# Will this change to a Trainium2 kernel pass its check?

The kernel runs 3 model parts in a row (persimmon, moonl, qwen317) on the 8 cores of one Trainium2 chip. It is written with Tile and Bass and kept as a source tree under src/, which a build step joins into one file. The check builds it, runs it in the instruction-level simulator with the race detector on, and compares the outputs with a reference. The source before the change passes.

## The change

~~~diff
--- a/src/moonl/enter.py
+++ b/src/moonl/enter.py
@@ -5,10 +5,11 @@
 from src.common.tables import column
 from src.moonl.config import BLOCKS, EPS, LATENT, LATENT_BLOCKS, WIDTH, rows
 Op, Act = mybir.AluOpType, mybir.ActivationFunctionType
-def norm_flip(job, half, src, gain, banks, wait):
+def norm_flip(job, half, src, gain, banks, wait, normed):
     m, n = job.mem, rows(half)
-    out, normed, room = getattr(m, f"own{half}"), m.normed2[:n, :], m.room3
-    job.touch(m.normed2, room)
+    out, room = getattr(m, f"own{half}"), m.room3
+    job.touch(normed, room)
+    normed = normed[:n, :]
     hold(job.act, *wait, job.normed2_read)
     squared = job.A.tick(job.act.activation(normed, src, Act.Square, accum_out=room[:n, 0:1]))
     scaled = inverse_root(job, room[:n, 1:2], room[:n, 0:1], 1.0 / WIDTH, EPS, squared)
--- a/src/moonl/middle.py
+++ b/src/moonl/middle.py
@@ -9,7 +9,7 @@
     job.touch(x, res)
     hold(job.dve, *job.tail_marks[half])
     marks, read = fold(job, received, n, WIDTH, fold_banks, x[:n, :], res[:])
-    out, flipped = norm_flip(job, half, res[:], "moonl_g_m", flip_banks, marks)
+    out, flipped = norm_flip(job, half, res[:], "moonl_g_m", flip_banks, marks, m.middle_normed)
     job.result([out, *(getattr(m, f"recv{t}") for t in HALVES[half])], [*flipped, read])
     return out
 
--- a/src/moonl/plan.py
+++ b/src/moonl/plan.py
@@ -36,9 +36,10 @@
     put("ownlat0", (128, 4, 48), BF16, 194688, (5, 10))
     put("own1", (128, 12, 32), BF16, 195072, (5, 10))
     put("ownlat1", (128, 4, 32), BF16, 195840, (5, 10))
-    put("normed2", (48, 1536), BF16, 130048, (7, 10))
+    put("entry_normed", (48, 1536), BF16, 156672, (6, 7))
+    put("middle_normed", (48, 1536), BF16, 130048, (8, 10))
     put("lat32", (48, 128), F32, 104448, (5, 7))
-    put("latn", (48, 512), BF16, 133120, (7, 7))
+    put("latn", (48, 512), BF16, 104960, (5, 7))
     put("room3", (128, 8), F32, 210816, (5, 11))
     put("own_angles", (48, 2, 2, 32), BF16, 210848, (1, 7))
     put("angles2", (128, 2, 5, 32), BF16, 211104, (1, 7))
--- a/src/persimmon/plan.py
+++ b/src/persimmon/plan.py
@@ -40,7 +40,7 @@
     put("qkv_bias", (128, 768), BF16, 178432, (0, 0))
     put("table32", (128, 560), F32, 181248, (0, 0))
     put("vec_rows", (128, 128), BF16, 183488, (0, 0))
-    put("res0", (48, 2048), F32, 156672, (1, 7))
+    put("res0", (48, 2048), F32, 156672, (1, 5))
     put("res1", (48, 2048), F32, 164864, (1, 7))
     for i in range(2):
         put(f"relu{i}", (128, 384), F32, 151552 + 1536 * i, (3, 4))
--- a/src/schedule.py
+++ b/src/schedule.py
@@ -19,16 +19,19 @@
 from src.qwen317 import plan as q_plan
 from src.qwen317 import prepare as q_prepare
 from src.qwen317 import project as q_project
-def persimmon_projections(job):
+def numbered(m, name, numbers):
+    return [getattr(m, f"{name}{i}") for i in numbers]
+def sender(job):
+    return lambda tile: getattr(job.mem, f"send{tile % 3}")
+def persimmon_opening(job):
     with job.section():
         projected, job.own_rows = p_opening.projections(job, p_plan.VECTORS + m_plan.VECTORS + q_plan.VECTORS)
         m_plan.load_projections(job, [projected])
-def persimmon_block(job):
-    m, x = job.mem, job.exchange
-    received = [getattr(m, f"recv{i}") for i in range(6)]
+def persimmon_attention_up(job):
+    m, x = job.mem, job.exchange
+    received = numbered(m, "recv", range(6))
     with x.block([*(r[:] for r in received), m.gathered0[:], m.gathered1[:]], sends=8):
-        attention = p_attention.begin(job)
-        steps = attention.tiles(range(6), lambda t: getattr(m, f"send{t % 3}"))
+        steps = p_attention.begin(job).tiles(range(6), sender(job))
         for t in range(6):
             with job.section():
                 _, rows, copies = next(steps)
@@ -38,8 +41,7 @@
                 with job.section():
                     p_middle.norm_rows(job, 0, job.own_rows[0])
                 x.gather(m.gathered0[:], m.flipped0[:])
-        for _ in steps:
-            raise AssertionError("attention has steps left")
+        assert next(steps, None) is None
         up = p_mlp.Up(job)
         with job.section():
             up.blocks(0, range(0, 4))
@@ -52,104 +54,128 @@
             m_plan.load_gate_up(job, [raised])
             m_plan.load_attention(job, [raised])
             m_attention.silence_copy(job)
+    job.up_ready = up.ready
+def enter_moonl(job, half):
+    m = job.mem
+    rows = getattr(m, f"rows{half}")
+    with job.section():
+        ready = p_tail.rows_out(job, half, m.ring(6, 7))[-1:]
+        job.tail_marks[half] = ready
+        own_x = rows[: m_config.rows(half), : m_config.WIDTH]
+        own, flipped = m_enter.norm_flip(job, half, own_x, "moonl_g_a", (m.banks[4], m.banks[5]), ready, m.entry_normed)
+        job.result([own], flipped)
+    job.exchange.gather(getattr(m, f"tokens{half}")[:], own[:])
+    return own, flipped
+def latent_moonl(job, half, own, flipped):
+    m = job.mem
+    with job.section():
+        job.touch(own)
+        lat, mark = m_enter.latent(job, half, own, flipped, m.banks[6], m.banks[7])
+        job.result([lat], [mark])
+    job.exchange.gather(getattr(m, f"latent{half}")[:], lat[:])
+def persimmon_down_moonl_entry(job):
+    m, x = job.mem, job.exchange
+    received = numbered(m, "recv", range(6))
+    gathers = [m.tokens0, m.tokens1, m.latent0, m.latent1]
+    job.tail_marks, job.normed2_read, job.latn_read = [None, None], None, None
+    with x.block([*(r[:] for r in received), *(g[:] for g in gathers)], sends=10):
+        banks = m.ring(0, 1, 2, 3)
+        for t in range(6):
+            rows = sender(job)(t)
+            with job.section():
+                copies, lowered = p_mlp.down(job, t, rows, banks, (job.up_ready, *job.wdn_marks))
+                job.result([rows], copies)
+            x.scatter(received[t][:], rows[:])
+            if t == 3:
+                entered = enter_moonl(job, 0)
+            if t == 4:
+                latent_moonl(job, 0, *entered)
+        projection = m_project.Projection(job)
+        with job.section():
+            m_plan.load_down(job, [lowered])
+            q_plan.load_keys(job, [lowered])
+            m_project.turn_tables(job, m.banks[4], [lowered])
+            job.result([m.tokens0], [projection.queries(0)])
+        entered = enter_moonl(job, 1)
+        with job.section():
+            job.result([m.latent0], projection.keys_values(0))
+        latent_moonl(job, 1, *entered)
+    return projection
+def moonl_attention(job, projection):
+    m, x = job.mem, job.exchange
+    received = numbered(m, "recv", range(5))
+    narrow = lambda t: t[:, : m_config.WIDTH]
+    attention = m_attention.begin(job, projection.marks)
+    with x.block([r[:] for r in received[:3]], sends=3):
+        steps = attention.tiles(m_config.HALVES[0], sender(job))
+        for t in m_config.HALVES[0]:
+            with job.section():
+                _, rows, copies = next(steps)
+                job.result([rows], copies)
+            x.scatter(narrow(received[t]), narrow(rows))
+        assert next(steps, None) is None
+    with job.section():
+        read = projection.queries(1)
+        full, moved = projection.keys_values(1)
+        job.result([m.tokens1, m.latent1], [read, full, moved])
+        q_plan.load_weights(job, [full])
+        q_plan.load_small(job, [full])
+        q_prepare.tables(job)
     y0 = [job.nc.dram_tensor(f"y0_rows{half}", [8, 48, 2048], BF16) for half in range(2)]
-    with x.block([*(r[:] for r in received), *(y[:, :, :] for y in y0)], sends=8):
-        banks, job.tail_marks = m.ring(0, 1, 2, 3), []
-        for t in range(6):
-            rows = getattr(m, f"send{t % 3}")
-            with job.section():
-                copies, lowered = p_mlp.down(job, t, rows, banks, (up.ready, *job.wdn_marks))
-                job.result([rows], copies)
-            x.scatter(received[t][:], rows[:])
-            if t in (4, 5):
-                half = t - 4
+    buffers = [*(r[:] for r in received[3:]), m.tokens0[:], m.tokens1[:], *(y[:, :, :] for y in y0)]
+    with x.block(buffers, sends=6):
+        steps = attention.tiles(m_config.HALVES[1], sender(job))
+        for t in m_config.HALVES[1]:
+            with job.section():
+                _, rows, copies = next(steps)
+                job.result([rows], copies)
+            x.scatter(narrow(received[t]), narrow(rows))
+            if t == 3:
                 with job.section():
-                    job.tail_marks.append(p_tail.rows_out(job, half, m.ring(6, 7))[-1:])
-                    if half:
-                        m_plan.load_down(job, [lowered])
-                        q_plan.load_keys(job, [lowered])
-                        q_plan.load_small(job, [lowered])
-                        m_project.turn_tables(job, m.banks[4], [lowered])
-                        q_prepare.tables(job)
-                        job.key_marks = [None] * 8
-                        q_prepare.flip_keys(job, range(16), m.ring(4, 5))
-                x.gather_rows(y0[half][:, :, :], getattr(m, f"rows{half}")[:])
-    for half in range(2):
-        p_tail.store(job, half, y0[half])
-def moonl_block(job):
-    m, x = job.mem, job.exchange
-    tokens, latents = [m.tokens0, m.tokens1], [m.latent0, m.latent1]
-    job.normed2_read = job.latn_read = None
-    flips = (m.banks[4], m.banks[5])
-    with x.block([t[:] for t in tokens + latents], sends=4):
+                    own = m_middle.norm_rows(job, 0, m.ring(7, 4), (m.banks[4], m.banks[5]))
+                x.gather(m.tokens0[:], own[:])
+        assert next(steps, None) is None
+        with job.section():
+            own = m_middle.norm_rows(job, 1, m.ring(7, 4), (m.banks[4], m.banks[5]))
+        x.gather(m.tokens1[:], own[:])
+        with job.section():
+            q_prepare.clear(job, [attention.read])
+            job.key_marks = [None] * 8
+            q_prepare.flip_keys(job, range(16), m.ring(0, 1, 2, 3))
+        gate_up = m_mlp.GateUp(job)
+        job.act.preload_act_table_set("silu_and_others")
         for half in range(2):
-            rows = getattr(m, f"rows{half}")[: m_config.rows(half), : m_config.WIDTH]
-            with job.section():
-                own, flipped = m_enter.norm_flip(job, half, rows, "moonl_g_a", flips, job.tail_marks[half])
-                job.touch(getattr(m, f"rows{half}"))
-                job.result([own], flipped)
-            x.gather(tokens[half][:], own[:])
-            with job.section():
-                job.touch(own)
-                lat, mark = m_enter.latent(job, half, own, flipped, m.banks[6], m.banks[7])
-                job.result([lat], [mark])
-            x.gather(latents[half][:], lat[:])
-        with job.section():
-            projection = m_project.Projection(job)
-            for half in range(2):
-                read = projection.queries(half)
-                full, moved = projection.keys_values(half)
-                job.result([tokens[half], latents[half]], [read, full, moved])
-            job.projected = full
-    received = [getattr(m, f"recv{i}") for i in range(6)]
-    with x.block([*(r[:] for r in received[:5]), *(t[:] for t in tokens)], sends=7):
-        attention = m_attention.begin(job, projection.marks)
-        steps = attention.tiles(range(5), lambda t: getattr(m, f"send{t % 3}"))
-        for t in range(5):
-            with job.section():
-                if t == 0:
-                    q_plan.load_weights(job, [job.projected])
-                _, rows, copies = next(steps)
-                job.result([rows], copies)
-            x.scatter(received[t][:, : m_config.WIDTH], rows[:, : m_config.WIDTH])
-            if t >= 3:
-                with job.section():
-                    own = m_middle.norm_rows(job, t - 3, m.ring(7, 4), flips)
-                x.gather(tokens[t - 3][:], own[:])
-        for _ in steps:
-            raise AssertionError("attention has steps left")
-        job.act.preload_act_table_set("silu_and_others")
-        gate_up = m_mlp.GateUp(job)
-        for half in range(2):
-            with job.section():
-                if half == 0:
-                    q_prepare.clear(job, [attention.read])
+            with job.section():
                 full = gate_up.blocks(half, range(m_config.HIDDEN_BLOCKS))
-                job.result([tokens[half]], [full])
-        job.gated = full
+                job.result([getattr(m, f"tokens{half}")], [full])
+            x.gather_rows(y0[half][:, :, :], getattr(m, f"rows{half}")[:])
+    with job.section():
+        q_plan.load_values(job, [full])
+    return gate_up, y0
+def moonl_down(job, gate_up):
+    m, x = job.mem, job.exchange
+    received = numbered(m, "recv", range(6))
+    narrow = lambda t: t[:, : m_config.WIDTH]
     y1 = [job.nc.dram_tensor(f"y1_rows{half}", [8, m_config.rows(half), m_config.WIDTH], BF16) for half in range(2)]
-    outs = [*(r[:] for r in received[:5]), received[5][:, : m_config.WIDTH], *(y[:, :, :] for y in y1)]
-    with x.block(outs, sends=8):
+    buffers = [*(r[:] for r in received[:5]), narrow(received[5]), *(y[:, :, :] for y in y1)]
+    with x.block(buffers, sends=8):
         banks = m.ring(0, 1, 2, 3)
         for t in (3, 4, 0, 1, 2):
-            rows = getattr(m, f"send{t % 3}")
-            with job.section():
-                if t == 3:
-                    q_plan.load_values(job, [job.gated])
+            rows = sender(job)(t)
+            with job.section():
                 copies, _ = m_mlp.down(job, t, rows, banks, gate_up.ready)
                 job.result([rows], copies)
-            x.scatter(received[t][:, : m_config.WIDTH], rows[:, : m_config.WIDTH])
-            if t in (4, 2):
-                half = 1 if t == 4 else 0
+            x.scatter(narrow(received[t]), narrow(rows))
+            if t in (1, 2):
+                half = 1 if t == 1 else 0
                 own = getattr(m, f"rows{half}")
                 with job.section():
                     m_tail.rows_out(job, half, m.ring(6, 7))
                 if half:
-                    x.stack_rows(received[5][:, : m_config.WIDTH], own[16:32, : m_config.WIDTH])
+                    x.stack_rows(narrow(received[5]), own[16:32, : m_config.WIDTH])
                 x.gather_rows(y1[half][:, :, :], own[: m_config.rows(half), : m_config.WIDTH])
-    for half in range(2):
-        m_tail.store(job, half, y1[half])
-def qwen317_block(job):
+    return y1
+def qwen317(job):
     m, x = job.mem, job.exchange
     banks, flip_bank = m.ring(0, 1, 2, 3), m.banks[4]
     with x.block([m.recv0[:]], sends=1):
@@ -172,8 +198,14 @@
     m_plan.place(job.mem)
     q_plan.place(job.mem)
     with job.tc.manual_schedule():
-        persimmon_projections(job)
-        persimmon_block(job)
-        moonl_block(job)
-        qwen317_block(job)
+        persimmon_opening(job)
+        persimmon_attention_up(job)
+        projection = persimmon_down_moonl_entry(job)
+        gate_up, y0 = moonl_attention(job, projection)
+        y1 = moonl_down(job, gate_up)
+        for half in range(2):
+            p_tail.store(job, half, y0[half])
+        qwen317(job)
+        for half in range(2):
+            m_tail.store(job, half, y1[half])
 
~~~

## Review

The diff moves the scratch of norm_flip to entry_normed and middle_normed, moves latn to 104960, and shortens res0. Starting from the hunk in src/moonl/plan.py: which offsets and phase ranges do the neighbouring tiles have, and which of them share bytes with the three moved tiles?

~~~text
$ cat -n src/moonl/plan.py | sed -n '1,80p'
1	import concourse.bass as bass
2	import numpy as np
3	from src.common import attend
4	from src.common.arena import BF16, F32
5	EIGHT, FOUR = ("core_a", "core_b", "hbm"), ("core_a", "core_b")
6	SHARDS = {
7	    "moonl_w_q": (None, FOUR),
8	    "moonl_w_lift": (None, FOUR),
9	    "moonl_w_o": (FOUR, None),
10	    "moonl_w_gate": (None, EIGHT),
11	    "moonl_w_up": (None, EIGHT),
12	    "moonl_w_down": (EIGHT, None),
13	}
14	VECTORS = [f"moonl_{n}" for n in ("g_a", "g_c", "g_m")]
15	def place(mem):
16	    put = mem.place
17	    put("tokens0", (128, 8, 12, 48), BF16, 0, (5, 9))
18	    put("tokens1", (128, 8, 12, 32), BF16, 9216, (5, 9))
19	    put("latent0", (128, 8, 4, 48), BF16, 15360, (5, 7))
20	    put("latent1", (128, 8, 4, 32), BF16, 18432, (5, 7))
21	    put("v2", (128, 5, 256), BF16, 20480, (7, 8))
22	    put("krT", (128, 5, 128), BF16, 23040, (7, 8))
23	    put("wq2", (128, 12, 384), BF16, 49152, (1, 7))
24	    put("wkv", (128, 12, 448), BF16, 58368, (1, 7))
25	    put("wlift", (128, 3, 512), BF16, 69120, (1, 7))
26	    put("wgu", (128, 12, 1024), BF16, 73728, (5, 9))
27	    put("wo2", (128, 2, 1536), BF16, 98304, (5, 8))
28	    put("wdn2", (128, 4, 1536), BF16, 139264, (7, 10))
29	    put("qnT", (128, 2, 5, 128), BF16, 151552, (7, 8))
30	    put("knT", (128, 2, 5, 128), BF16, 154112, (7, 8))
31	    put("hid2T", (128, 4, 5, 128), BF16, 151552, (9, 10))
32	    put("res20", (48, 1536), F32, 156672, (8, 11))
33	    put("res21", (32, 1536), F32, 164864, (8, 11))
34	    attend.place(mem, "m_", 173056, (8, 8))
35	    put("own0", (128, 12, 48), BF16, 193536, (5, 10))
36	    put("ownlat0", (128, 4, 48), BF16, 194688, (5, 10))
37	    put("own1", (128, 12, 32), BF16, 195072, (5, 10))
38	    put("ownlat1", (128, 4, 32), BF16, 195840, (5, 10))
39	    put("normed2", (48, 1536), BF16, 130048, (7, 10))
40	    put("lat32", (48, 128), F32, 104448, (5, 7))
41	    put("latn", (48, 512), BF16, 133120, (7, 7))
42	    put("room3", (128, 8), F32, 210816, (5, 11))
43	    put("own_angles", (48, 2, 2, 32), BF16, 210848, (1, 7))
44	    put("angles2", (128, 2, 5, 32), BF16, 211104, (1, 7))
45	    put("odd_flag", (128, 1), F32, 211744, (0, 8))
46	    put("qrT", (128, 5, 128), BF16, 122880, (7, 8))
47	    put("wide_angles", (128, 5, 128), BF16, 176896, (7, 7))
48	    put("latp", (128, 3, 5, 128), BF16, 173056, (7, 7))
49	    put("qt", (128, 384), F32, 135424, (7, 7))
50	    put("qx", (128, 384), F32, 136960, (7, 7))
51	    put("qraw", (128, 384), BF16, 138496, (7, 7))
52	    for i in range(2):
53	        put(f"turn2_{i}", (128, 5, 128), F32, 124160 + 2560 * i, (7, 7))
54	        put(f"silu{i}", (128, 384), F32, 134144 + 1536 * i, (9, 9))
55	def load_projections(job, after):
56	    m, ins, load = job.mem, job.ins, job.stream.load
57	    job.touch(m.wq2, m.wkv, m.wlift, m.angles2, m.own_angles, m.odd_flag)
58	    odd = job.rank % 2
59	    by_block = lambda name: ins[f"moonl_{name}"].rearrange("(k p) c -> p k c", p=128)
60	    job.wkv_mark = load(m.wkv[:], by_block("w_kv"), after)
61	    job.wq2_marks = []
62	    for h in range(2):
63	        for first, width, at in ((0, 128, 128 * h), (128, 64, 256 + 64 * h)):
64	            src = by_block("w_q")[:, :, bass.ds(odd * 192 + (192 * h + first), width)]
65	            job.wq2_marks.append(load(m.wq2[:, :, at : at + width], src, after))
66	    job.wlift_mark = load(m.wlift[:], by_block("w_lift")[:, :, bass.ds(odd * 256, 512)], after)
67	    job.angle2_marks = []
68	    for j, n in enumerate(("cos", "sin")):
69	        src = ins[f"moonl_{n}"]
70	        job.angle2_marks.append(load(m.angles2[:, j], src.rearrange("(t p) c -> p t c", p=128)))
71	        for t in range(5):
72	            half, at = t // 3, 16 * (t % 3)
73	            own = src[bass.ds(job.rank * 16 + 128 * t, 16), :]
74	            job.angle2_marks.append(load(m.own_angles[at : at + 16, half, j, :], own))
75	    flags = job.nc.inline_tensor(np.repeat(np.array([[1.0], [0.0]], np.float32), 128, axis=1), name="odd_flags")
76	    job.flag_mark = load(m.odd_flag[:], flags[bass.ds(odd, 1), :].rearrange("o p -> p o"))
77	def load_attention(job, after):
78	    m, odd = job.mem, job.rank % 2
79	    job.touch(m.wo2)
80	    wo = job.ins["moonl_w_o"][bass.ds(odd * 128, 256), :].rearrange("(k p) c -> p k c", p=128)
~~~

The diff puts entry_normed at 156672, the first byte of res0 in the diff, with res20 there from phase 8; knT ends at 154112 plus 2*5*128*2, which is 156672. From the res0 hunk: where are res0, normed, latn, touch and the place rule used in src/?

~~~text
$ grep -rnE 'res0|res\{|normed2|_normed|\blatn\b|latn_read|def touch|def place\b|tail_marks|def result|def section' src
src/qwen317/plan.py:10:def place(mem):
src/moonl/plan.py:15:def place(mem):
src/moonl/plan.py:39:    put("normed2", (48, 1536), BF16, 130048, (7, 10))
src/moonl/plan.py:41:    put("latn", (48, 512), BF16, 133120, (7, 7))
src/moonl/enter.py:10:    out, normed, room = getattr(m, f"own{half}"), m.normed2[:n, :], m.room3
src/moonl/enter.py:11:    job.touch(m.normed2, room)
src/moonl/enter.py:12:    hold(job.act, *wait, job.normed2_read)
src/moonl/enter.py:17:    marks, job.normed2_read = flip_rows(job, normed, n, BLOCKS, banks, out, gain, None, (ready,))
src/moonl/enter.py:21:    out, lat, room, spin = getattr(m, f"ownlat{half}"), m.latn, m.room3, m.lat32
src/moonl/enter.py:27:    hold(act, full, job.latn_read)
src/moonl/enter.py:45:    job.latn_read = job.P.tick(last)
src/moonl/enter.py:46:    hold(act, job.latn_read)
src/moonl/middle.py:10:    hold(job.dve, *job.tail_marks[half])
src/schedule.py:57:        banks, job.tail_marks = m.ring(0, 1, 2, 3), []
src/schedule.py:67:                    job.tail_marks.append(p_tail.rows_out(job, half, m.ring(6, 7))[-1:])
src/schedule.py:82:    job.normed2_read = job.latn_read = None
src/schedule.py:88:                own, flipped = m_enter.norm_flip(job, half, rows, "moonl_g_a", flips, job.tail_marks[half])
src/common/arena.py:19:    def place(self, name, shape, dtype, at, phases):
src/common/job.py:19:    def section(self):
src/common/job.py:27:    def touch(self, *tensors):
src/common/job.py:32:    def result(self, tensors, marks):
src/common/attend.py:6:def place(mem, prefix, at, phases):
src/persimmon/tail.py:7:    rows, res = getattr(m, f"rows{half}"), getattr(m, f"res{half}")
src/persimmon/plan.py:11:def place(mem):
src/persimmon/plan.py:29:        put(f"squares{i}", (128, 8, 64), F32, 164864 + 2048 * i, (0, 0))
src/persimmon/plan.py:43:    put("res0", (48, 2048), F32, 156672, (1, 7))
src/build.py:181:    def place(name):
~~~

The grep shows a tile res{half} named by an f-string in src/persimmon/tail.py line 7, and norm_flip and latent are in src/moonl/enter.py. From that list: in lines 1 to 60 of enter.py, what orders each write of normed and latn?

~~~text
$ cat -n src/moonl/enter.py | sed -n '1,60p'
1	from concourse import mybir
2	from src.common.flip import flip_rows
3	from src.common.norms import inverse_root
4	from src.common.order import hold
5	from src.common.tables import column
6	from src.moonl.config import BLOCKS, EPS, LATENT, LATENT_BLOCKS, WIDTH, rows
7	Op, Act = mybir.AluOpType, mybir.ActivationFunctionType
8	def norm_flip(job, half, src, gain, banks, wait):
9	    m, n = job.mem, rows(half)
10	    out, normed, room = getattr(m, f"own{half}"), m.normed2[:n, :], m.room3
11	    job.touch(m.normed2, room)
12	    hold(job.act, *wait, job.normed2_read)
13	    squared = job.A.tick(job.act.activation(normed, src, Act.Square, accum_out=room[:n, 0:1]))
14	    scaled = inverse_root(job, room[:n, 1:2], room[:n, 0:1], 1.0 / WIDTH, EPS, squared)
15	    hold(job.dve, scaled)
16	    ready = job.V.tick(job.dve.tensor_scalar(normed, src, room[:n, 1:2], None, Op.mult))
17	    marks, job.normed2_read = flip_rows(job, normed, n, BLOCKS, banks, out, gain, None, (ready,))
18	    return out, marks
19	def latent(job, half, own, flipped, bank, flip_bank):
20	    m, n, pe, act, dve = job.mem, rows(half), job.pe, job.act, job.dve
21	    out, lat, room, spin = getattr(m, f"ownlat{half}"), m.latn, m.room3, m.lat32
22	    job.touch(m.wkv, lat, room, spin, m.own_angles, m.table16, m.vec_cols, bank.pair, flip_bank.pair)
23	    hold(pe, *flipped, job.wkv_mark, bank.free)
24	    for k in range(BLOCKS):
25	        last = pe.matmul(bank.f32[:n, :448], own[:, k, :], m.wkv[:, k, :], start=k == 0, stop=k == BLOCKS - 1)
26	    full = job.P.tick(last)
27	    hold(act, full, job.latn_read)
28	    squared = job.A.tick(act.activation(lat[:n, :LATENT], bank.f32[:n, :LATENT], Act.Square, accum_out=room[:n, 2:3]))
29	    scaled = inverse_root(job, room[:n, 3:4], room[:n, 2:3], 1.0 / LATENT, EPS, squared)
30	    hold(dve, scaled, *job.angle2_marks)
31	    dve.tensor_scalar(lat[:n, :LATENT], bank.f32[:n, :LATENT], room[:n, 3:4], None, Op.mult)
32	    cos, sin = m.own_angles[:n, half, 0, :], m.own_angles[:n, half, 1, :]
33	    lo, hi = bank.f32[:n, LATENT : LATENT + 32], bank.f32[:n, LATENT + 32 : LATENT + 64]
34	    for i, (a, b) in enumerate(((lo, cos), (hi, sin), (hi, cos), (lo, sin))):
35	        bank.free = job.V.tick(dve.tensor_tensor(spin[:n, 32 * i : 32 * i + 32], a, b, Op.mult))
36	    hold(dve, bank.free)
37	    for copy in range(2):
38	        at = LATENT + 64 * copy
39	        dve.tensor_tensor(lat[:n, at : at + 32], spin[:n, 0:32], spin[:n, 32:64], Op.subtract)
40	        ready = job.V.tick(dve.tensor_tensor(lat[:n, at + 32 : at + 64], spin[:n, 64:96], spin[:n, 96:128], Op.add))
41	    hold(pe, ready, flip_bank.free)
42	    for k in range(LATENT_BLOCKS + 1):
43	        piece = flip_bank.b16[:, n * k : n * k + n]
44	        last = pe.transpose(piece, lat[:n, 128 * k : 128 * k + 128], job.ident[:n, :n])
45	    job.latn_read = job.P.tick(last)
46	    hold(act, job.latn_read)
47	    for k in range(LATENT_BLOCKS):
48	        act.activation(out[:, k, :], flip_bank.b16[:, n * k : n * k + n], Act.Copy, scale=column(job, "moonl_g_c", k))
49	    flip_bank.free = job.A.tick(act.activation(out[:, 3, :], flip_bank.b16[:, 3 * n : 4 * n], Act.Copy))
50	    return out, flip_bank.free
~~~

The grep pointed to src/persimmon/plan.py line 43 for res0 and line 11 for its place function. From the shortened res0 range: which persimmon tiles of the same offsets as entry_normed, latn and middle_normed live on into phases 5 to 7?

~~~text
$ cat -n src/persimmon/plan.py | sed -n '8,62p'
8	    **{f"persimmon_w_{n}": (EIGHT, None) for n in ("o", "down")},
9	}
10	VECTORS = [f"persimmon_{n}" for n in ("g_m", "b_m", "b_up")]
11	def place(mem):
12	    put = mem.place
13	    put("x", (128, 6, 2048), BF16, 0, (0, 0))
14	    put("gathered0", (128, 8, 16, 48), BF16, 0, (1, 4))
15	    put("gathered1", (128, 8, 16, 48), BF16, 12288, (1, 4))
16	    put("hT", (128, 16, 768), BF16, 24576, (0, 0))
17	    for i in range(6):
18	        put(f"recv{i}", (128, 2048), BF16, 24576 + 4096 * i, (1, 11))
19	    put("wqkv", (128, 3, 16, 256), BF16, 49152, (0, 0))
20	    put("wup", (128, 16, 1024), BF16, 73728, (0, 4))
21	    put("wdn", (128, 8, 2048), BF16, 106496, (0, 6))
22	    put("wo", (128, 2, 2048), BF16, 139264, (0, 2))
23	    put("qkT", (128, 4, 768), BF16, 147456, (0, 2))
24	    put("v", (128, 6, 256), BF16, 153600, (0, 2))
25	    put("hidT", (128, 8, 6, 128), BF16, 139264, (3, 6))
26	    for i in range(2):
27	        put(f"qk{i}", (128, 8, 64), F32, 156672 + 2048 * i, (0, 0))
28	        put(f"turned{i}", (128, 8, 64), F32, 160768 + 2048 * i, (0, 0))
29	        put(f"squares{i}", (128, 8, 64), F32, 164864 + 2048 * i, (0, 0))
30	        put(f"crossed{i}", (128, 8, 32), F32, 168960 + 1024 * i, (0, 0))
31	        put(f"qkr{i}", (128, 512), BF16, 171008 + 1024 * i, (0, 0))
32	        put(f"qk_sums{i}", (128, 16), F32, 173056 + 64 * i, (0, 0))
33	    put("turn_a", (128, 6, 2, 64), F32, 173184, (0, 0))
34	    put("turn_b", (128, 6, 2, 32), F32, 176256, (0, 0))
35	    put("angles", (128, 2, 6, 16), BF16, 177792, (0, 0))
36	    put("head_gain", (128, 2, 64), F32, 183744, (0, 0))
37	    put("small_rows", (1, 896), BF16, 184256, (0, 0))
38	    put("norm_cols16", (128, 2, 16), BF16, 179968, (0, 0))
39	    put("norm_cols", (128, 2, 16), F32, 180032, (0, 0))
40	    put("qkv_bias", (128, 768), BF16, 178432, (0, 0))
41	    put("table32", (128, 560), F32, 181248, (0, 0))
42	    put("vec_rows", (128, 128), BF16, 183488, (0, 0))
43	    put("res0", (48, 2048), F32, 156672, (1, 7))
44	    put("res1", (48, 2048), F32, 164864, (1, 7))
45	    for i in range(2):
46	        put(f"relu{i}", (128, 384), F32, 151552 + 1536 * i, (3, 4))
47	    attend.place(mem, "p_", 173056, (1, 2))
48	    for i in range(3):
49	        put(f"send{i}", (128, 2048), BF16, 181248 + 4096 * i, (1, 11))
50	    put("flipped0", (128, 16, 48), BF16, 193536, (1, 4))
51	    put("flipped1", (128, 16, 48), BF16, 195072, (1, 4))
52	    put("rows0", (48, 2048), BF16, 196608, (1, 11))
53	    put("rows1", (48, 2048), BF16, 200704, (1, 11))
54	    put("table16", (128, 560), BF16, 204800, (0, 11))
55	    put("vec_cols", (128, 128), F32, 205920, (0, 11))
56	    put("bias_rows", (33, 2048), BF16, 206432, (0, 7))
57	    put("ones", (33, 128), BF16, 211776, (0, 7))
58	    put("room", (128, 32), F32, 210528, (0, 11))
59	    put("room2", (128, 32), F32, 210656, (0, 11))
60	    put("eps", (128, 2), F32, 210784, (0, 11))
61	def load_inputs(job):
62	    m, ins, load = job.mem, job.ins, job.stream.load
~~~

Those lines show normed guarded by wait and normed2_read, latn by latn_read, and hidT, wdn and res1 in persimmon/plan.py as the persimmon tiles still placed in phase 6 near the moved ones. From the touch call in norm_flip and the result calls of its callers in the diff: what does src/common/job.py make touch, result and section order?

~~~text
$ cat -n src/common/job.py | sed -n '1,75p'
1	from contextlib import contextmanager
2	from src.common.arena import Arena
3	from src.common.exchange import Exchange
4	from src.common.order import Clock, hold
5	from src.common.stream import Stream
6	class Job:
7	    def __init__(self, tc, ins, outs):
8	        self.tc, self.nc, self.ins, self.outs = tc, tc.nc, ins, outs
9	        nc = tc.nc
10	        self.pe, self.dve, self.act, self.pool, self.sp = nc.tensor, nc.vector, nc.scalar, nc.gpsimd, nc.sync
11	        self.P, self.V, self.A, self.G = (Clock(tc, f"{n}_count") for n in ("pe", "dve", "act", "pool"))
12	        self.mem = Arena(nc)
13	        self.early, self.late = tc.alloc_semaphore("section_open"), tc.alloc_semaphore("section_result")
14	        self.stream = Stream(self, depth=12)
15	        self.exchange = Exchange(self)
16	        self.rank = self.sp.partition_id()
17	        self.done, self.results = None, []
18	    @contextmanager
19	    def section(self):
20	        self.done, self.results = {(self.early, 1): [], (self.late, 1): []}, []
21	        with self.tc.tile_critical(done=self.done):
22	            self.pe.nop().then_inc(self.early, 1)
23	            yield
24	            hold(self.pool, *self.results)
25	            self.pool.nop().then_inc(self.late, 1)
26	        self.done = None
27	    def touch(self, *tensors):
28	        listed = self.done[self.early, 1]
29	        for t in tensors:
30	            if all(t.name != x.name for x in listed):
31	                listed.append(t[:])
32	    def result(self, tensors, marks):
33	        self.done[self.late, 1] += [t[:] for t in tensors]
34	        self.results += marks
~~~

job.py lines 20 to 34 show that touch lists tensors under the section's opening nop on the tensor engine and result lists them under a gpsimd nop that holds for the marks. From line 2 and the place calls: does Arena enforce phase ranges, and how does it place two tiles on the same bytes, such as res0 and entry_normed?

~~~text
$ cat -n src/common/arena.py | sed -n '1,70p'
1	from concourse import mybir
2	from src.common.order import Ring
3	F32, BF16 = mybir.dt.float32, mybir.dt.bfloat16
4	SIZE = {F32: 4, BF16: 2}
5	BASE = 16512
6	BYTES = 212736
7	class Bank:
8	    def __init__(self, pair, half):
9	        self.pair = pair
10	        self.f32 = pair[:, 512 * half : 512 * half + 512]
11	        self.b16 = self.f32.bitcast(BF16)
12	        self.free = None
13	class Arena:
14	    def __init__(self, nc):
15	        self.nc, self.placed, self.mem = nc, [], {}
16	        self.slab = nc.alloc_sbuf_tensor("slab", [128, BYTES], mybir.dt.uint8)
17	        self.pairs = [nc.alloc_psum_tensor(f"pair{i}", [128, 1024], F32) for i in range(4)]
18	        self.banks = [Bank(self.pairs[i // 2], i % 2) for i in range(8)]
19	    def place(self, name, shape, dtype, at, phases):
20	        size = SIZE[dtype]
21	        for n in shape[1:]:
22	            size *= n
23	        assert at % 32 == 0 and at + size <= BYTES, (name, at, size)
24	        for other, lo, hi, first, last in self.placed:
25	            apart = at >= hi or lo >= at + size or phases[0] > last or first > phases[1]
26	            assert apart, f"{name} at {at}+{size} meets {other} at {lo}..{hi}"
27	        self.placed.append((name, at, at + size, *phases))
28	        self.mem[name] = self.nc.alloc_sbuf_tensor_at(name, list(shape), dtype, offset=BASE + at)
29	        return self.mem[name]
30	    def __getattr__(self, name):
31	        return self.__dict__["mem"][name]
32	    def ring(self, *numbers):
33	        return Ring(self.banks[i] for i in numbers)
~~~

arena.py lines 24 to 26 show that overlap is refused where phase ranges meet, and otherwise two names may share raw bytes. The earlier grep put a res0 access at line 7 of src/persimmon/tail.py: what does rows_out do with res there, and which marks does it return?

~~~text
$ cat -n src/persimmon/tail.py | sed -n '1,50p'
1	from src.common.fold import fold
2	from src.common.order import hold
3	from src.persimmon.config import HALVES, TILES, WIDTH
4	ROWS = 48
5	def rows_out(job, half, banks):
6	    m = job.mem
7	    rows, res = getattr(m, f"rows{half}"), getattr(m, f"res{half}")
8	    received = [getattr(m, f"recv{t}") for t in HALVES[half]]
9	    job.touch(res, m.ones, m.bias_rows)
10	    hold(job.pe, job.bias_row_marks[1], job.ones_ready)
11	    bias = m.ones[32:33, :], m.bias_rows[32:33, :]
12	    marks, read = fold(job, received, ROWS, WIDTH, banks, res, rows, bias)
13	    job.result([rows, *received], [*marks, read])
14	    return marks
15	def store(job, half, source):
16	    out = job.outs[0].rearrange("(t r i) d -> r t i d", t=TILES, r=8)
17	    for j, t in enumerate(HALVES[half]):
18	        job.sp.dma_start(out[:, t], source[:, 16 * j : 16 * j + 16, :])
~~~

tail.py lines 12 to 14 return fold's marks after work on res, and plan.py line 20 puts latn's new bytes 104960 to 105984 inside wup, which ends at 73728 plus 128-row width 16*1024*2, 106496. From the dropped wait names in the diff: where are the flip and product helpers, and which marks, banks and holds do they use?

~~~text
$ grep -rnE '^def |^class |^    def |normed2_read|\.free\b|hold\(' src/common
src/common/flip.py:5:def flip_rows(job, src, rows, blocks, banks, out, gain, bias=None, wait=()):
src/common/flip.py:8:    hold(pe, *wait)
src/common/flip.py:12:        hold(pe, bank.free)
src/common/flip.py:16:        hold(job.dve if which else job.act, full)
src/common/flip.py:26:        bank.free = (job.V if which else job.A).tick(last)
src/common/flip.py:27:        marks.append(bank.free)
src/common/products.py:4:def partial_sums(job, banks, rows, blocks, weights, width, out, wait=(), tokens=128):
src/common/products.py:6:    hold(pe, *wait)
src/common/products.py:10:        hold(pe, bank.free)
src/common/products.py:15:            hold(job.dve, full)
src/common/products.py:16:            bank.free = job.V.tick(job.dve.tensor_copy(out[:, cut], bank.f32[:tokens, :]))
src/common/products.py:18:            hold(job.act, full)
src/common/products.py:19:            bank.free = job.A.tick(job.act.activation(out[:, cut], bank.f32[:tokens, :], Act.Copy))
src/common/products.py:20:        marks.append(bank.free)
src/common/arena.py:7:class Bank:
src/common/arena.py:8:    def __init__(self, pair, half):
src/common/arena.py:12:        self.free = None
src/common/arena.py:13:class Arena:
src/common/arena.py:14:    def __init__(self, nc):
src/common/arena.py:19:    def place(self, name, shape, dtype, at, phases):
src/common/arena.py:30:    def __getattr__(self, name):
src/common/arena.py:32:    def ring(self, *numbers):
src/common/stream.py:2:class Stream:
src/common/stream.py:3:    def __init__(self, job, depth):
src/common/stream.py:6:    def load(self, dst, src, after=()):
src/common/stream.py:10:        hold(sp, *after)
src/common/stream.py:14:class Batch:
src/common/stream.py:15:    def __init__(self, job, engine, name):
src/common/stream.py:17:    def load(self, dst, src):
src/common/stream.py:20:    def landed(self):
src/common/tables.py:9:def build(job):
src/common/tables.py:20:    hold(job.dve, batch.landed())
src/common/tables.py:24:def adder(job, tile, rows):
src/common/tables.py:27:def swap(job):
src/common/tables.py:29:def vectors(job, names):
src/common/tables.py:39:def columns(job, bank):
src/common/tables.py:42:    hold(job.pe, job.tables_ready, job.vec_landed)
src/common/tables.py:44:    hold(job.dve, flipped)
src/common/tables.py:45:    bank.free = job.cols_ready = job.V.tick(job.dve.tensor_copy(m.vec_cols[:, :n], bank.b16[:, :n]))
src/common/tables.py:46:def column(job, name, k):
(109 lines in all)
~~~

The grep showed that flip_rows and partial_sums hold for bank.free and the passed wait, with copies on either engine. The diff now runs keys_values(1) after three attention tiles, while plan.py line 34 starts the m_ tiles at latp's byte 173056. From that place call: how far do the m_ tiles reach, past wide_angles at 176896?

~~~text
$ cat -n src/common/attend.py | sed -n '1,75p'
1	from concourse import mybir
2	from src.common.arena import BF16, F32
3	from src.common.order import Ring, Slot, hold
4	Op, Act = mybir.AluOpType, mybir.ActivationFunctionType
5	AX = mybir.AxisListType
6	def place(mem, prefix, at, phases):
7	    for i in range(2):
8	        mem.place(f"{prefix}probs{i}", (128, 768), BF16, at + 1536 * i, phases)
9	        mem.place(f"{prefix}probsT{i}", (128, 768), BF16, at + 3072 + 1536 * i, phases)
10	        mem.place(f"{prefix}mixT{i}", (128, 256), BF16, at + 6144 + 512 * i, phases)
11	    mem.place(f"{prefix}soft_room", (128, 8), F32, at + 7168, phases)
12	class Unit:
13	    def __init__(self, tile, head):
14	        self.tile, self.head, self.keys = tile, head, 128 * (tile + 1)
15	class Attention:
16	    def __init__(self, job, view):
17	        m = job.mem
18	        self.job, self.view = job, view
19	        self.score_banks = Ring([m.banks[0:2], m.banks[2:4]])
20	        self.flip_banks, self.mix_bank = m.ring(4, 5), m.banks[6]
21	        self.out_banks, self.late_banks = m.ring(7), m.ring(7, 0, 1, 2, 3)
22	        pair = lambda name: Ring([Slot(getattr(m, f"{view.prefix}{name}{i}")) for i in range(2)])
23	        self.probs, self.flips, self.mixes = pair("probs"), pair("probsT"), pair("mixT")
24	        self.room = getattr(m, f"{view.prefix}soft_room")
25	        self.rooms = Ring([self.room[:, 2 * i : 2 * i + 2] for i in range(4)])
26	        self.chunks, self.copies = [], []
27	    def tiles(self, tiles, send):
28	        units = [Unit(t, h) for t in tiles for h in range(self.view.heads)]
29	        n = len(units)
30	        for i in range(-2, n + 1):
31	            if i + 2 < n:
32	                self.scores(units[i + 2])
33	            if 0 <= i + 1 < n:
34	                self.soften(units[i + 1])
35	            if 0 <= i < n:
36	                self.flip(units[i])
37	            if i >= 1:
38	                self.mix(units[i - 1])
39	            for _ in range(self.view.chunks_a_step):
40	                if self.chunks:
41	                    yield from self.output(self.out_banks)
42	            if i >= 1 and units[i - 1].head == self.view.heads - 1:
43	                self.collect(units[i - 1], send(units[i - 1].tile))
44	        while self.chunks:
45	            yield from self.output(self.late_banks)
46	    def scores(self, u):
47	        job, pe = self.job, self.job.pe
48	        u.banks = self.score_banks.next()
49	        u.pair = u.banks[0].pair
50	        job.touch(u.pair, job.mem.table16, *self.view.operands[0])
51	        hold(pe, u.banks[0].free, u.banks[1].free, *self.view.score_marks(u.tile))
52	        for start in range(0, u.keys, 512):
53	            stop = min(start + 512, u.keys)
54	            terms = self.view.score_terms(u.head, u.tile, slice(start, stop))
55	            for j, (q, k) in enumerate(terms):
56	                ends = stop < u.keys and j == len(terms) - 1
57	                pe.matmul(u.pair[:, start:stop], q, k, start=j == 0, stop=ends)
58	        u.scored = job.P.tick(pe.matmul(u.pair[:, u.keys - 128 : u.keys], job.ident, job.causal, start=False, stop=True))
59	    def soften(self, u):
60	        job = self.job
61	        u.probs, room = self.probs.next(), self.rooms.next()
62	        top, u.total = room[:, 0:1], room[:, 1:2]
63	        job.touch(u.pair, self.room, u.probs.t)
64	        u.p, s = u.probs.t[:, : u.keys], u.pair[:, : u.keys]
65	        hold(job.dve, u.scored)
66	        maxed = job.V.tick(job.dve.tensor_reduce(top, s, AX.X, Op.max, negate=True))
67	        hold(job.act, maxed, u.probs.free)
68	        u.exped = job.A.tick(job.act.activation(u.p, s, Act.Exp, bias=top, accum_out=u.total))
69	        u.banks[0].free = u.banks[1].free = u.exped
70	    def flip(self, u):
71	        job, dve, pe = self.job, self.job.dve, self.job.pe
72	        hold(dve, u.exped)
73	        inverted = job.V.tick(dve.reciprocal(u.total, u.total))
74	        hold(dve, inverted)
75	        ready = job.V.tick(dve.tensor_scalar(u.p, u.p, u.total, None, Op.mult))
~~~

attend.py lines 8 to 11 put probsT0 at 176128 and probsT1 at 177664, 1536 bytes each, so with wide_angles' 5*128*2 bytes at 176896 they share 176896 to 178176; probs0, probs1 and the first 768 bytes of probsT0 cover latp. From these names: where are wide_angles, latp and turn2 written and read?

~~~text
$ grep -rnE 'wide_angles|\.latp|turn2_|angles2\b|qnT|knT|krT|qrT|\bv2\b|def (queries|keys_values|turn_tables|down|begin|rows_out)|\.q(t|x|raw)\b' src/moonl
src/moonl/tail.py:4:def rows_out(job, half, banks):
src/moonl/mlp.py:36:def down(job, tile, out, banks, wait):
src/moonl/project.py:6:def turn_tables(job, bank, after):
src/moonl/project.py:8:    job.touch(m.turn2_0, m.turn2_1, m.angles2, m.wide_angles, m.table16, bank.pair)
src/moonl/project.py:10:    for j, table in enumerate((m.turn2_0, m.turn2_1)):
src/moonl/project.py:12:            dst = m.wide_angles[:, :, 32 * part : 32 * part + 32]
src/moonl/project.py:14:            widened = job.G.tick(pool.tensor_scalar(dst, m.angles2[:, j], sign, None, Op.mult))
src/moonl/project.py:17:            last = pe.transpose(bank.b16[:, 128 * t : 128 * t + 128], m.wide_angles[:, t, :], job.ident)
src/moonl/project.py:22:        bank.free = job.turn2_ready = job.A.tick(act.activation(table[:], src, Act.Copy, scale=SCALE))
src/moonl/project.py:40:    def queries(self, half):
src/moonl/project.py:47:        job.touch(m.wq2, m.qnT, m.qrT, m.table16, m.turn2_0, m.turn2_1, m.qraw, m.qt, m.qx)
src/moonl/project.py:49:        raw = m.qraw[:, :width]
src/moonl/project.py:57:            dst = by_tile(m.qnT[:, h, part, :])
src/moonl/project.py:65:        hold(dve, copied, job.turn2_ready)
src/moonl/project.py:66:        dve.tensor_tensor(m.qt[:, :width], raw, flat(m.turn2_0), Op.mult)
src/moonl/project.py:68:        swapped.free = V.tick(dve.tensor_tensor(m.qx[:, :width], swapped.f32[:, :width], flat(m.turn2_1), Op.mult))
src/moonl/project.py:70:        self.turned = V.tick(dve.tensor_tensor(flat(m.qrT), m.qt[:, :width], m.qx[:, :width], Op.add))
src/moonl/project.py:73:    def keys_values(self, half):
src/moonl/project.py:77:        job.touch(m.wlift, m.knT, m.krT, m.v2, m.latp)
src/moonl/project.py:80:            dst = m.latp[:, k, part, :] if k < LATENT_BLOCKS else m.krT[:, part, :]
src/moonl/project.py:85:        source = lambda k: m.latp[:, k, part, :].rearrange("p t c -> p (t c)")
src/moonl/project.py:89:            dst = m.knT[:, h, part, :].rearrange("p t c -> p (t c)")
src/moonl/project.py:98:                last = pe.matmul(bank.f32[:, :256], m.latp[:, k, t, :], values[:, k, :, PLAIN:], start=k == 0, stop=k == LATENT_BLOCKS - 1)
src/moonl/project.py:101:            bank.free = self.marks["v"][t] = job.V.tick(dve.tensor_copy(m.v2[:, t, :], bank.f32[:, :256]))
src/moonl/plan.py:21:    put("v2", (128, 5, 256), BF16, 20480, (7, 8))
src/moonl/plan.py:22:    put("krT", (128, 5, 128), BF16, 23040, (7, 8))
src/moonl/plan.py:29:    put("qnT", (128, 2, 5, 128), BF16, 151552, (7, 8))
src/moonl/plan.py:30:    put("knT", (128, 2, 5, 128), BF16, 154112, (7, 8))
src/moonl/plan.py:44:    put("angles2", (128, 2, 5, 32), BF16, 211104, (1, 7))
src/moonl/plan.py:46:    put("qrT", (128, 5, 128), BF16, 122880, (7, 8))
src/moonl/plan.py:47:    put("wide_angles", (128, 5, 128), BF16, 176896, (7, 7))
src/moonl/plan.py:53:        put(f"turn2_{i}", (128, 5, 128), F32, 124160 + 2560 * i, (7, 7))
src/moonl/plan.py:57:    job.touch(m.wq2, m.wkv, m.wlift, m.angles2, m.own_angles, m.odd_flag)
src/moonl/plan.py:70:        job.angle2_marks.append(load(m.angles2[:, j], src.rearrange("(t p) c -> p t c", p=128)))
src/moonl/attention.py:10:        self.operands = [m.qnT, m.knT, m.qrT, m.krT], [m.v2], [m.wo2]
src/moonl/attention.py:18:        plain = (m.qnT[:, head, tile, :], flat(m.knT[:, head])[:, keys])
src/moonl/attention.py:19:        return [plain, (m.qrT[part, tile, :], flat(m.krT[part])[:, keys])]
src/moonl/attention.py:23:        return self.mem.v2[:, block, VALUE * head : VALUE * head + VALUE]
src/moonl/attention.py:34:def begin(job, marks):
~~~

The grep shows wide_angles in project.py lines 8 to 17 within turn_tables, so its overlap with probsT has no later reader in src/moonl; latp recurs in keys_values. From the diff's two-block split, with queries(1) outside the block that gathers tokens1: how does src/common/exchange.py, imported in job.py line 3, count sends and signal arrival?

~~~text
$ cat -n src/common/exchange.py | sed -n '1,80p'
1	from contextlib import contextmanager
2	CORES = 8
3	ALL = [list(range(CORES))]
4	class Exchange:
5	    def __init__(self, job):
6	        self.job, self.call, self.used = job, None, 0
7	    @contextmanager
8	    def block(self, buffers, sends):
9	        with self.job.tc.collective(replica_groups=ALL, sems=sends, shared_outs=buffers) as self.call:
10	            self.used = 0
11	            yield
12	    def send(self, dst, src, **pattern):
13	        sem = self.call.sems[self.used]
14	        self.used += 1
15	        count = self.call.remote_dma_broadcast_einops(dst, src, remote_sem=sem, **pattern)
16	        self.call.wait_inc(sem, count, acquire=[dst])
17	    def scatter(self, dst, src):
18	        self.send(dst, src, rearrange="R (S i) n -> S (R i) n")
19	    def gather(self, dst, src):
20	        self.send(dst, src, repeat="R p k i -> S p R k i")
21	    def gather_rows(self, dst, src):
22	        self.send(dst, src, repeat="R p n -> S R p n")
23	    def stack_rows(self, dst, src):
24	        self.send(dst, src, repeat="R p n -> S (R p) n")
~~~

exchange.py lines 9 to 16 give each send its own semaphore and acquire its destination, so the diff's 10, 3, 6 and 8 sends match their calls. From the moved load_keys, load_small, tables, clear and flip_keys calls: where does src/qwen317/plan.py place their tiles, until which phase, and do those bytes meet entry_normed, middle_normed, latn or the m_ tiles?

~~~text
$ cat -n src/qwen317/plan.py | sed -n '8,87p'
8	}
9	VECTORS = ["qwen317_g_a"]
10	def place(mem):
11	    put = mem.place
12	    put("kcache", (128, 16, 512), BF16, 106496, (7, 11))
13	    put("wqkv3", (128, 16, 512), BF16, 57344, (8, 11))
14	    put("wo3", (128, 2, 2048), BF16, 49152, (8, 11))
15	    put("vcache", (128, 16, 4, 128), BF16, 73728, (10, 11))
16	    put("spread_q", (128, 16, 32), BF16, 98304, (9, 11))
17	    put("spread_p", (128, 4, 16, 32), BF16, 99328, (9, 11))
18	    put("gain3", (32, 2, 128), BF16, 206432, (8, 11))
19	    put("angles3", (32, 2, 64), BF16, 206944, (8, 11))
20	    put("turn3", (32, 2, 2, 128), F32, 207200, (8, 11))
21	    put("pick", (32, 2), F32, 209248, (8, 11))
22	    put("x3", (16, 2048), F32, 0, (11, 11))
23	    put("h3", (16, 2048), BF16, 8192, (11, 11))
24	    put("h3T", (128, 16, 32), BF16, 23424, (11, 11))
25	    put("qk3", (32, 2, 128), F32, 12800, (11, 11))
26	    put("v3", (32, 128), F32, 13824, (11, 11))
27	    put("turned3", (32, 2, 128), F32, 14336, (11, 11))
28	    put("crossed3", (32, 2, 128), F32, 15360, (11, 11))
29	    put("junk3", (32, 128), F32, 16384, (11, 11))
30	    put("qkr3", (32, 2, 128), BF16, 16896, (11, 11))
31	    put("stats3", (32, 16), F32, 17408, (11, 11))
32	    put("p3", (32, 512), BF16, 17472, (11, 11))
33	    put("mix3", (32, 128), F32, 18496, (11, 11))
34	    put("mixr3", (32, 128), BF16, 19008, (11, 11))
35	    put("mixT3", (128, 32), BF16, 19264, (11, 11))
36	    put("y3", (16, 2048), BF16, 19328, (11, 11))
37	def load_keys(job, after):
38	    m = job.mem
39	    job.touch(m.kcache)
40	    src = job.ins["qwen317_k_past"].rearrange("b o (p j) e -> p (b o) (j e)", j=4)
41	    job.kcache_marks = [job.stream.load(m.kcache[:, 4 * i : 4 * i + 4, :], src[:, 4 * i : 4 * i + 4], after) for i in range(4)]
42	def load_values(job, after):
43	    m = job.mem
44	    job.touch(m.vcache)
45	    src = job.ins["qwen317_v_past"].rearrange("b o (p j) e -> p (b o) j e", j=4)
46	    job.vcache_marks = [job.stream.load(m.vcache[:, 4 * i : 4 * i + 4], src[:, 4 * i : 4 * i + 4], after) for i in range(4)]
47	def load_weights(job, after):
48	    m, load = job.mem, job.stream.load
49	    job.touch(m.wqkv3, m.wo3)
50	    job.wqkv3_marks = []
51	    for n, at, width in (("q", 0, 256), ("k", 256, 128), ("v", 384, 128)):
52	        w = job.ins[f"qwen317_w_{n}"].rearrange("(k p) c -> p k c", p=128)
53	        job.wqkv3_marks.append(load(m.wqkv3[:, :, at : at + width], w, after))
54	    wo = job.ins["qwen317_w_o"].rearrange("(k p) c -> p k c", p=128)
55	    job.wo3_mark = load(m.wo3[:], wo, after)
56	def load_small(job, after):
57	    m, ins, load = job.mem, job.ins, job.stream.load
58	    job.touch(m.gain3, m.angles3, m.pick)
59	    job.small3_marks = []
60	    for j, n in enumerate(("g_qn", "g_kn")):
61	        g = ins[f"qwen317_{n}"].rearrange("(o c) -> o c", o=1).broadcast_to([32, 128])
62	        job.small3_marks.append(load(m.gain3[:, j, :], g, after))
63	    for j, n in enumerate(("cos", "sin")):
64	        job.small3_marks.append(load(m.angles3[:, j, :], ins[f"qwen317_{n}"].broadcast_to([32, 64]), after))
65	    pick = job.nc.inline_tensor((np.arange(32)[:, None] % 2 == np.arange(2)[None, :]).astype(np.float32), name="pick")
66	    job.small3_marks.append(load(m.pick[:], pick[:, :], after))
~~~

src/qwen317/plan.py places kcache at 106496, above latn's end at 105984, and bias_rows' bytes take gain3 from phase 8; no qwen tile of phases 6 to 8 meets the moved tiles, and the m_ tiles start at 173056. Left open: the bodies of fold, keys_values, mlp.down and the attention marks. Does the check confirm a pass?

## Verdict

1. The change runs half 0 of MoonL entry inside Persimmon's down loop, half 1 after it, and splits MoonL attention around queries(1) and keys_values(1).
2. Scratch over wdn. normed2 (130048) and latn (133120) lie in wdn (106496 to 139264), live until phase 6; old entry came after the loop. Now entry_normed lies at 156672 and latn at 104960 to 105984, below wdn and kcache. Closed by the plans.
3. entry_normed over res0. norm_flip holds ACT for the last mark of rows_out (enter.py 12, tail.py 12-14). That it covers all reads of res0 rests on fold, unread: likely, open.
4. latn over wup. wup ends in phase 4; enter.py 26-27 holds ACT for a later PE tick, so the older matmuls come first. Second use holds latn_read.
5. middle_normed holds normed2_read and is written after the down loop.
6. latp shares bytes with m_probs and m_probsT0, wide_angles with m_probsT. Apart from its placement in plan.py, wide_angles is named in turn_tables alone within src/moonl. latp against probs rests on PE order: soften waits on scored (attend.py 65-67); the latp writer's hold was unread, likely a PE tick. This risk weighs most; open, likely ordered.
7. Sends: 6+4=10, 3, 2+2+2=6, 5+1+2=8; each has its own semaphore (exchange.py 13-16).
8. load_small overwrites bias_rows after full, later than both tails. Nothing read makes a hazard fire.

Forecast: passes.

## The check

~~~text
tile_stack_persimmon_moonl_qwen317.py: 38 modules, 1706 lines
Relative error of output 0 in the simulator: 3.856e-03
Relative error of output 1 in the simulator: 5.331e-03
Relative error of output 2 in the simulator: 5.075e-03
1 passed
~~~

## What the pass rests on

The check passed, which confirms the pass but leaves fold, keys_values and mlp.down unread. The choice that matters most is likely to keep norm_flip's scratch outside wdn while tiles 4 and 5 still need it. From plan.py line 21, where wdn is placed: which src/persimmon lines load, touch and read wdn?

~~~text
$ grep -rnE 'wdn|def down|partial_sums' src/persimmon
src/persimmon/mlp.py:3:from src.common.products import partial_sums
src/persimmon/mlp.py:36:def down(job, tile, out, banks, wait):
src/persimmon/mlp.py:38:    job.touch(m.hidT, m.wdn)
src/persimmon/mlp.py:40:    weights = lambda k, cut: m.wdn[:, k, cut]
src/persimmon/mlp.py:41:    return partial_sums(job, banks, rows, HIDDEN_BLOCKS, weights, WIDTH, out, wait)
src/persimmon/plan.py:21:    put("wdn", (128, 8, 2048), BF16, 106496, (0, 6))
src/persimmon/plan.py:87:    job.touch(m.wo, m.wup, m.wdn)
src/persimmon/plan.py:92:    wdn = ins["persimmon_w_down"].rearrange("(k p) c -> p k c", p=128)
src/persimmon/plan.py:93:    job.wdn_marks = [load(m.wdn[:, 2 * k : 2 * k + 2, :], wdn[:, 2 * k : 2 * k + 2, :]) for k in range(4)]
~~~

The call names of the diff and the earlier listing of src/common/products.py lines 4 to 20 lead to the matmul loop that the down projections share. In which order does partial_sums read the weights, and does it read every block and column of them for each tile?

~~~text
$ cat -n src/common/products.py | sed -n '1,22p'
1	from concourse import mybir
2	from src.common.order import hold
3	Act = mybir.ActivationFunctionType
4	def partial_sums(job, banks, rows, blocks, weights, width, out, wait=(), tokens=128):
5	    pe, marks = job.pe, []
6	    hold(pe, *wait)
7	    for n in range(width // 512):
8	        bank, cut = banks.next(), slice(512 * n, 512 * n + 512)
9	        job.touch(bank.pair)
10	        hold(pe, bank.free)
11	        for k in range(blocks):
12	            last = pe.matmul(bank.f32[:tokens, :], rows(k), weights(k, cut), start=k == 0, stop=k == blocks - 1)
13	        full = job.P.tick(last)
14	        if n % 2:
15	            hold(job.dve, full)
16	            bank.free = job.V.tick(job.dve.tensor_copy(out[:, cut], bank.f32[:tokens, :]))
17	        else:
18	            hold(job.act, full)
19	            bank.free = job.A.tick(job.act.activation(out[:, cut], bank.f32[:tokens, :], Act.Copy))
20	        marks.append(bank.free)
21	    return marks, full
~~~

The two results show down reading wdn for each tile through partial_sums, column cut by cut over all blocks k, with no reload between tiles in the lines printed. This patch returns entry_normed to 130048, inside wdn, under the phase label (7, 7) that Arena accepts. Does the down projection of tile 4 then read normalised rows in place of weights?

Keeping entry_normed out of wdn guards the weights of tiles 4 and 5, because enter_moonl(0) now runs after tile 3. At 130048 the 3072 bytes fall 23552 bytes into wdn: block 5 columns 1536 to 2047 and block 6 columns 0 to 1023, on 48 partitions. flip_rows holds the tensor engine for the finished rows, so tile 4's matmuls are ordered after the overwrite and no race should be reported; instead the n=0, k=6 matmul at src/common/products.py line 12 should read bytes last written through entry_normed.

~~~diff
--- a/src/moonl/plan.py
+++ b/src/moonl/plan.py
@@ -36,7 +36,7 @@
     put("ownlat0", (128, 4, 48), BF16, 194688, (5, 10))
     put("own1", (128, 12, 32), BF16, 195072, (5, 10))
     put("ownlat1", (128, 4, 32), BF16, 195840, (5, 10))
-    put("entry_normed", (48, 1536), BF16, 156672, (6, 7))
+    put("entry_normed", (48, 1536), BF16, 130048, (7, 7))
     put("middle_normed", (48, 1536), BF16, 130048, (8, 10))
     put("lat32", (48, 128), F32, 104448, (5, 7))
     put("latn", (48, 512), BF16, 104960, (5, 7))
~~~

Bad read: the build should succeed, then the simulator should stop at src/common/products.py line 12, in the down projection of tile 4, reporting that wdn's bytes were last written through entry_normed. No deadlock and no race detector message should appear.

~~~text
tile_stack_persimmon_moonl_qwen317.py: 38 modules, 1706 lines
E   concourse.bass_interp.WorkerFailure: Worker process crashed during simulation: 1 (exit code 1), 2 (exit code 1), 3 (exit code 1), 4 (exit code 1), 5 (exit code 1), 6 (exit code 1), 7 (exit code 1), 8 (exit code 1)
E   Worker 1 raised RuntimeError: Attempt to read data for sbuf tensor timed_kernel/wdn_108 (id: 19) accessed memory that's potentially conflicting with
E     - timed_kernel/entry_normed_188 (debug: Some(OpDebugInfo(OpDebugInfoData { op_name: None, tensorizer_id: None, filename: Some("tile_stack_persimmon_moonl_qwen317.py"), lineno: Some(56), bass_funcname: Some("common_arena__Arena.place"), kernel_name: Some("test_tile_stack_persimmon_moonl_qwen317:timed_kernel"), 
E    [len(self.mem_ids) = 141]
E   caused by RuntimeError: in instruction I-3350: OpDebugInfo(OpDebugInfoData { op_name: None, tensorizer_id: None, filename: Some("tile_stack_persimmon_moonl_qwen317.py"), lineno: Some(510), bass_funcname: Some("common_products__partial_sums"), kernel_name: Some("test_tile_stack_persimmon_moonl_qwen317:timed_kernel"), 
E   (The other workers' errors are in this exception's `raised`, and on stderr.)
1 failed
~~~

## Why

In the changed kernel, enter_moonl for half 0 follows tile 3 of Persimmon's down loop, before down for tiles 4 and 5 reads wdn again (src/persimmon/mlp.py line 40). The change passes with entry_normed at 156672, outside wdn's 106496 to 139264. With entry_normed alone moved to 130048, inside wdn, the run stopped in partial_sums: a read of wdn met memory potentially conflicting with entry_normed. The message does not name the tile or block, and no race was reported. The runs do not isolate latn's move, the hold that separates entry_normed from res0, or the order between latp and the m_ probabilities.

In these versions, norm_flip scratch on wdn's bytes held where it was written after Persimmon's down loop, and failed where it was written between two of that loop's tiles.

Read before the verdict: src/moonl/plan.py:1-80, src/moonl/enter.py:1-60, src/persimmon/plan.py:8-62, src/common/job.py:1-75, src/common/arena.py:1-70, src/persimmon/tail.py:1-50, src/common/attend.py:1-75, src/common/exchange.py:1-80, src/qwen317/plan.py:8-87.
